# Will this change to a Trainium2 kernel pass its check?

The kernel runs 3 model parts in a row (tinystar, lstm, stablelm) on the 8 cores of one Trainium2 chip. It is written with Tile and Bass and kept as a source tree under src/, which a build step joins into one file. The check builds it, runs it in the instruction-level simulator with the race detector on, and compares the outputs with a reference. The source before the change passes.

## The change

~~~diff
--- a/src/duet.py
+++ b/src/duet.py
@@ -61,17 +61,14 @@
                 self.exchange.gather(sl.x[:], ls.first[:])
             if n == 3:
                 norm.power(lanes, c, sl)
-            if n == 5:
-                lanes.nc.gpsimd.memset(sl.qx[:], 0.0)
         with Section(lanes, "last_rows") as s:
             self.keys.turn(s, 32 - self.keys.next)
             self.stream.pump(s, 1)
             self.project(3)(s)
-        for px in sl.px:
-            lanes.nc.gpsimd.memset(px[:], 0.0)
         send_outputs()
         with Section(lanes, "decode") as s:
             d = attend.Decode(s, arena, c, sl)
+            d.prepare()
             for g in range(4):
                 d.scores(g)
             for g in range(4):
--- a/src/schedule.py
+++ b/src/schedule.py
@@ -38,11 +38,13 @@
     buffers = [*(t[:] for t in (*ts.kvall, *ls.xt, *ls.state, sl.x, sl.mixall, sl.y2all)), y0all[:, :, :], y1all[:, :, :]]
     vectors = lanes.dma("sl_vectors")
     with Exchange(tc, SENDS, buffers) as exchange:
-        tinystar.run(lanes, arena, c, ts, stream, exchange, ins)
-        with Section(lanes, "sl_small") as s:
-            stablelm_load.small(s, ins, sl, vectors)
-        with Section(lanes, "sl_columns") as s:
-            stablelm_load.columns(s, arena, c, sl, 4)
+        def between():
+            with Section(lanes, "sl_small") as s:
+                stablelm_load.small(s, ins, sl, vectors)
+        def before_last():
+            with Section(lanes, "sl_columns") as s:
+                stablelm_load.columns(s, arena, c, sl, 4)
+        tinystar.run(lanes, arena, c, ts, stream, exchange, ins, between, before_last)
         def send_outputs():
             exchange.gather(y0all[:, :, :], ls.y0[:])
             exchange.gather(y1all[:, :, :], ls.y1[:].rearrange("b s u -> b (s u)"))
--- a/src/stablelm/attend.py
+++ b/src/stablelm/attend.py
@@ -5,6 +5,11 @@
     def __init__(self, s, arena, c, p):
         self.s, self.nc, self.arena, self.c, self.p = s, s.lanes.nc, arena, c, p
         self.scored, self.turned, self.weighed, self.spreads, self.mixed, self.taken = ({} for _ in range(6))
+    def prepare(self):
+        s, p = self.s, self.p
+        for px in p.px:
+            s.dve.mark(self.nc.vector.memset(px[:], 0.0))
+        s.done(s.dve, *p.px)
     def scores(self, g):
         s, nc, p = self.s, self.nc, self.p
         ps = self.arena.bank(g)
--- a/src/stablelm/heads.py
+++ b/src/stablelm/heads.py
@@ -73,6 +73,7 @@
     return k
 def spread(s, arena, c, p, ready):
     nc = s.lanes.nc
+    n = s.dve.mark(nc.vector.memset(p.qx[:], 0.0))
     s.pe.wait(s.act, ready)
     for u, (lane, do) in enumerate(((s.dve, nc.vector.tensor_copy), (s.act, nc.scalar.copy))):
         ps = arena.bank16(6 + u)
@@ -81,6 +82,7 @@
             last = nc.tensor.transpose(ps[:, i * P:(i + 1) * P], p.qd[:, 2 * u + i, :], c.ident[:])
         k = s.pe.mark(last)
         lane.wait(s.pe, k)
+        lane.wait(s.dve, n)
         src = ps[:, 0:2 * P].rearrange("p (h b) -> p h b", b=BATCH)
         out = p.qx[:].rearrange("p b (h s) -> p s h b", s=2)
         for t in range(2):
--- a/src/stablelm/load.py
+++ b/src/stablelm/load.py
@@ -3,13 +3,12 @@
 from src.common.types import P, Alu
 from src.stablelm.config import BATCH, CHUNK, E, GROUPS, KT, OWN, PER
 def small(s, ins, p, lane):
-    act = s.lanes.nc.scalar
     for n, name in enumerate(("stablelm_g_a", "stablelm_b_a")):
-        s.load(lane, p.rows[n * KT:(n + 1) * KT, :], ins[name].rearrange("(r p) -> r p", p=P), engine=act)
+        s.load(lane, p.rows[n * KT:(n + 1) * KT, :], ins[name].rearrange("(r p) -> r p", p=P))
     for n, name in enumerate(("stablelm_b_q", "stablelm_b_k", "stablelm_b_v")):
-        s.load(lane, p.bias[:, n * OWN:(n + 1) * OWN], ins[name].rearrange("(o n) -> o n", o=1), engine=act)
+        s.load(lane, p.bias[:, n * OWN:(n + 1) * OWN], ins[name].rearrange("(o n) -> o n", o=1))
     for n, name in enumerate(("stablelm_cos", "stablelm_cos", "stablelm_sin", "stablelm_sin")):
-        s.load(lane, p.cs16[:, n, :], ins[name][0:1, :].partition_broadcast(P).rearrange("p o n -> p (o n)"), engine=act)
+        s.load(lane, p.cs16[:, n, :], ins[name][0:1, :].partition_broadcast(P).rearrange("p o n -> p (o n)"))
     s.done(lane, p.rows, p.bias, p.cs16)
 def columns(s, arena, c, p, bank):
     nc, n = s.lanes.nc, 2 * KT
--- a/src/tinystar/attend.py
+++ b/src/tinystar/attend.py
@@ -68,7 +68,8 @@
         s.pe.wait(s.act, self.keyed)
         s.pe.wait(s.dve, self.based[g])
         nc.tensor.matmul(ps, lhsT=p.kt[:, j, :], rhs=p.qt[:, g, first:], start=True, stop=False)
-        self.turned[g, j] = s.pe.mark(nc.tensor.matmul(ps[:, 0:P], lhsT=self.c.ident[:], rhs=p.maskt[:, j % 2, :], start=False, stop=True))
+        mask = p.maskt[:, j % 2].rearrange("p m n -> p (m n)")[:, 0:512 - first]
+        self.turned[g, j] = s.pe.mark(nc.tensor.matmul(ps, lhsT=self.c.ident[:], rhs=mask, start=False, stop=True))
         self.chunks.append(None)
     def weigh(self, g, j):
         s, p, n = self.s, self.p, 8 * g + j
--- a/src/tinystar/layers.py
+++ b/src/tinystar/layers.py
@@ -1,6 +1,6 @@
 from src.tinystar import attend, ffn, project, start
 from src.tinystar.config import E, LAYERS
-def run(lanes, arena, c, p, stream, exchange, ins):
+def run(lanes, arena, c, p, stream, exchange, ins, between, before_last):
     gap, vectors = start.run(lanes, arena, c, p, stream, ins)
     for l in range(LAYERS):
         project.run(lanes, arena, c, p, l)
@@ -11,5 +11,8 @@
         if l == 0:
             start.second_vectors(lanes, arena, c, p)
             lanes.nc.gpsimd.memset(p.qt[E:E + 1, :, :], 0.0)
+            between()
+        else:
+            before_last()
         ffn.run(lanes, arena, c, p, l, stream, ((1, 6), (1, 10))[l])
 
--- a/src/tinystar/load.py
+++ b/src/tinystar/load.py
@@ -9,8 +9,7 @@
     view = lambda name: ins[name][l, :, :].rearrange("(p k) n -> p k n", k=KT)
     return Load(p.wkv[l], (p.wkv[l][:, :, 0:E], view("tinystar_w_k")), (p.wkv[l][:, :, E:P], view("tinystar_w_v")))
 def vectors(s, ins, p, l, lane):
-    act = s.lanes.nc.scalar
-    load = lambda out, in_: s.load(lane, out, in_, engine=act)
+    load = lambda out, in_: s.load(lane, out, in_, engine=None if l else s.lanes.nc.scalar)
     for at, name in ((G_A, "g_a"), (B_A, "b_a"), (G_M, "g_m"), (B_M, "b_m")):
         load(p.vec16[l][:, at:at + KT], ins["tinystar_" + name][l, :].rearrange("(p k) -> p k", k=KT))
     load(p.vec16[l][:, B_UP:B_Q].rearrange("p (b k) -> p b k", k=KT), ins["tinystar_b_up"][l, :].rearrange("(b p k) -> p b k", p=P, k=KT))
--- a/src/tinystar/plan.py
+++ b/src/tinystar/plan.py
@@ -30,7 +30,9 @@
         self.hid = act.take("ts_hid", [P, FFN // P, P], BF16)
         const = arena.region("const", skip=2048)
         self.mask = const.take("ts_mask", [P, 2 * P], BF16)
-        self.maskt = const.take("ts_maskt", [P, 2, P], BF16)
+        late = arena.region("act", skip=43904)
+        assert act.at <= late.at
+        self.maskt = late.take("ts_maskt", [P, 2, 4, P], BF16)
         self.rows = [const.take(f"ts_rows{l}", [1, 2 * D], BF16) for l in range(LAYERS)]
         self.vrows = [const.take(f"ts_vrows{l}", [VECTORS - B_Q, P], BF16) for l in range(LAYERS)]
         self.vec16 = [const.take(f"ts_vec16{l}", [P, B_Q], BF16) for l in range(LAYERS)]
--- a/src/tinystar/start.py
+++ b/src/tinystar/start.py
@@ -3,10 +3,11 @@
 from src.common.types import F32, P, Alu
 from src.tinystar import load
 from src.tinystar.config import E, EPS, HALF, LAYERS, NEG, ROWS
-def constants(nc, p, gap):
+def gaps(nc, gap):
     for g in range(P // ROWS):
         nc.gpsimd.iota(gap[ROWS * g:ROWS * (g + 1), :], [[-128, 2], [-1, 8], [-8, 16]], base=0, channel_multiplier=8,
                        allow_small_or_imprecise_dtypes=True)
+def rows_beyond(nc, p):
     nc.gpsimd.memset(p.qt[E:P, :, :], 0.0)
     nc.gpsimd.memset(p.kt[E:P, :, :], 0.0)
     nc.gpsimd.memset(p.kt[E:E + 1, :, :], 1.0)
@@ -22,13 +23,15 @@
         last = nc.tensor.transpose(ps[:, j * P:(j + 1) * P], p.mask[:, j * P:(j + 1) * P], c.ident[:])
     n = s.pe.mark(last)
     s.act.wait(s.pe, n)
-    s.act.mark(nc.scalar.copy(p.maskt[:].rearrange("p j n -> p (j n)"), ps))
-    s.done(s.dve, gap, p.mask, c.core)
+    s.act.mark(nc.scalar.copy(p.maskt[:, :, 0, :], ps.rearrange("p (j n) -> p j n", n=P)))
+    s.dve.mark(nc.vector.memset(p.maskt[:, :, 1:4, :], 0.0))
+    s.done(s.dve, gap, p.mask, p.maskt, c.core)
     s.done(s.act, p.maskt, arena.pairs[3])
     s.done(s.pe, arena.pairs[3])
 def run(lanes, arena, c, p, stream, ins):
     nc = lanes.nc
     gap = arena.region("act", skip=36 * 1024).take("gap", [P, 2 * P], F32)
+    gaps(nc, gap)
     tokens, vectors = lanes.dma("tokens"), [lanes.dma(f"vectors{l}") for l in range(LAYERS)]
     with Section(lanes, "start") as s:
         load.first(s, ins, c, p, tokens)
@@ -45,7 +48,7 @@
         s.done(s.dve, arena.pairs[2])
     return gap, vectors
 def later(lanes, arena, c, p, ins, gap, vectors):
-    constants(lanes.nc, p, gap)
+    rows_beyond(lanes.nc, p)
     with Section(lanes, "masks") as s:
         masks(s, arena, c, p, gap)
         load.vectors(s, ins, p, 1, vectors[1])
~~~

## Review

The diff moves ts_maskt from the const region to the act region at skip 43904 with an assertion on act.at. This look at src/tinystar/plan.py asks what other tiles lie in act, at which offsets, and how large they are.

~~~text
$ cat -n src/tinystar/plan.py | sed -n '1,60p'
1	from src.common.stream import Slots
2	from src.common.types import BF16, F32, P
3	from src.tinystar.config import B_Q, D, E, FFN, GROUPS, JT, KT, LAYERS, VECTORS
4	class Plan:
5	    def __init__(self, arena):
6	        act = arena.region("act")
7	        self.x = [act.take(f"ts_x{h}", [P, D // 2], F32) for h in range(2)]
8	        self.kvall = [act.take("ts_kvall0", [P, 8, P], BF16)]
9	        self.wkv = [act.take("ts_wkv0", [P, KT, P], BF16)]
10	        act = arena.region("act", skip=12 * 1024)
11	        self.kvall.append(act.take("ts_kvall1", [P, 8, P], BF16))
12	        self.wkv.append(act.take("ts_wkv1", [P, KT, P], BF16))
13	        self.xn = act.take("ts_xn", [P, D], BF16)
14	        self.ht = act.take("ts_ht", [P, KT, P], BF16)
15	        self.qt = act.take("ts_qt", [P, GROUPS, 512], BF16)
16	        self.kt = act.take("ts_kt", [P, JT, P], BF16)
17	        self.kv = act.take("ts_kv", [P, P], BF16)
18	        self.vrow = act.take("ts_vrow", [P, JT, P], BF16)
19	        self.vt = act.take("ts_vt", [P, JT, E], BF16)
20	        self.st = act.take("ts_st", [P, 2, 6], F32)
21	        self.mv = act.take("ts_mv", [P, 2], F32)
22	        self.rstd = act.take("ts_rstd", [P, 1], F32)
23	        self.top = act.take("ts_top", [P, 12], BF16)
24	        self.pt = [act.take(f"ts_pt{i}", [P, 512], BF16) for i in range(4)]
25	        self.ones = act.take("ts_ones", [P, E], BF16)
26	        self.inv = act.take("ts_inv", [P, 4], F32)
27	        self.diag = act.take("ts_diag", [P, 4, P], BF16)
28	        self.wide = act.take("ts_wide", [E, 512], F32)
29	        self.mix = act.take("ts_mix", [P, KT, P], BF16)
30	        self.hid = act.take("ts_hid", [P, FFN // P, P], BF16)
31	        const = arena.region("const", skip=2048)
32	        self.mask = const.take("ts_mask", [P, 2 * P], BF16)
33	        self.maskt = const.take("ts_maskt", [P, 2, P], BF16)
34	        self.rows = [const.take(f"ts_rows{l}", [1, 2 * D], BF16) for l in range(LAYERS)]
35	        self.vrows = [const.take(f"ts_vrows{l}", [VECTORS - B_Q, P], BF16) for l in range(LAYERS)]
36	        self.vec16 = [const.take(f"ts_vec16{l}", [P, B_Q], BF16) for l in range(LAYERS)]
37	        self.vec = [const.take(f"ts_vec{l}", [P, VECTORS], F32) for l in range(LAYERS)]
38	        ring = arena.region("ring")
39	        self.slots = Slots([ring.take(f"ts_w{i}", [P, 6, D], BF16) for i in range(7)])
~~~

Lines 6 to 30 of plan.py show act tiles of tinystar; their byte sizes still need D, KT, GROUPS, JT, E and FFN. Following arena.region and take from plan.py, this look asks which files place tiles in the regions, with which skips, and how a region is defined.

~~~text
$ grep -rnE 'region\(|def take|^(B_Q|D|E|FFN|GROUPS|JT|KT|VECTORS|HALF|B_UP|G_A)[ ,=]|arena\.view|Arena\(' src
src/tinystar/config.py:3:KT = D // 128
src/tinystar/config.py:7:JT = 8
src/tinystar/config.py:8:HALF = D // 2
src/tinystar/config.py:9:GROUPS, PER = 3, 4
src/tinystar/config.py:11:G_A, B_A, G_M, B_M, B_UP, B_Q, B_KV = 0, 6, 12, 18, 24, 48, 60
src/tinystar/config.py:12:VECTORS = 61
src/tinystar/start.py:31:    gap = arena.region("act", skip=36 * 1024).take("gap", [P, 2 * P], F32)
src/tinystar/plan.py:6:        act = arena.region("act")
src/tinystar/plan.py:10:        act = arena.region("act", skip=12 * 1024)
src/tinystar/plan.py:31:        const = arena.region("const", skip=2048)
src/tinystar/plan.py:38:        ring = arena.region("ring")
src/schedule.py:30:    arena, lanes = Arena(nc), Lanes(tc)
src/common/arena.py:15:    def take(self, name, shape, dtype):
src/common/arena.py:31:    def region(self, name, skip=0):
src/common/stream.py:23:    def take(self):
src/common/consts.py:7:        region = arena.region("const")
src/common/consts.py:12:        scratch = arena.region("ring")
src/common/types.py:6:GROUPS = [list(range(CORES))]
src/lstm/config.py:2:KT = HID // 128
src/lstm/plan.py:5:        early = arena.region("act", skip=3072)
src/lstm/plan.py:7:        act = arena.region("act", skip=12 * 1024)
src/lstm/plan.py:19:        self.y0 = arena.region("act", skip=46080).take("y0", [P, FT * P], BF16)
src/lstm/plan.py:20:        const = arena.region("const", skip=11 * 1024)
src/lstm/plan.py:24:        self.w_in = arena.region("ring").take("ls_w_in", [P, KT, 4 * P], BF16)
src/lstm/plan.py:25:        self.w_back = arena.region("ring", skip=9 * 1024).take("ls_w_back", [P, KT, 4 * P], BF16)
src/lstm/plan.py:26:        self.h0 = [arena.region("ring", skip=(8 + 9 * i) * 1024).take(f"ls_h0{i}", [SEQS, HID // 2], BF16) for i in range(2)]
src/lstm/plan.py:27:        late = arena.region("ring", skip=62 * 1024)
src/stablelm/config.py:2:HALF = D // 2
src/stablelm/config.py:3:KT = D // 128
src/stablelm/config.py:6:GROUPS, PER = 4, 32
src/stablelm/plan.py:7:        const = arena.region("const", skip=14 * KB + 512)
src/stablelm/plan.py:16:        raw = arena.region("raw")
src/stablelm/plan.py:18:        self.w.append(arena.region("ring", skip=54 * KB).take("sl_wv", [P, KT, OWN], BF16))
src/stablelm/plan.py:19:        self.w_o = arena.region("ring", skip=9 * KB).take("sl_w_o", [P, KT, OWN], BF16)
src/stablelm/plan.py:20:        keys = arena.region("keys")
src/stablelm/plan.py:22:        self.values = [arena.region(name, skip=skip).take(f"sl_v{i}", [P, CHUNK, RUN], BF16) for i, (name, skip) in enumerate(VALUES)]
src/stablelm/plan.py:23:        early = arena.region("act")
src/stablelm/plan.py:30:        early = arena.region("act", skip=3 * KB)
src/stablelm/plan.py:35:        self.xn = arena.region("act", skip=43904).take("sl_xn", [P, HALF], BF16)
src/stablelm/plan.py:36:        late = arena.region("act", skip=12 * KB)
(42 lines in all)
~~~

The previous result placed lstm y0 at act 46080, gap at 36864 and stablelm xn at 43904. The diff moves loads of p.rows, p.bias and p.cs16 into layer 0. This look at src/stablelm/plan.py asks where those tiles, px, qx and sl_columns' outputs lie.

~~~text
$ cat -n src/stablelm/plan.py | sed -n '1,64p'
1	from src.common.types import BF16, F32, P
2	from src.stablelm.config import BATCH, CHUNK, GROUPS, HALF, HEADS, KT, OWN, PER, ROT, RUN
3	KB = 1024
4	VALUES = (("ring", 18 * KB), ("ring", 27 * KB), ("ring", 36 * KB), ("ring", 45 * KB), ("raw", 0), ("raw", 8 * KB), ("ring", 54 * KB), ("ring", 0))
5	class Plan:
6	    def __init__(self, arena):
7	        const = arena.region("const", skip=14 * KB + 512)
8	        self.rows = const.take("sl_rows", [2 * KT, P], BF16)
9	        self.vec = const.take("sl_vec", [P, 2 * KT], F32)
10	        self.bias = const.take("sl_bias", [1, 3 * OWN], BF16)
11	        self.cs16 = const.take("sl_cs16", [P, 4, ROT], BF16)
12	        self.cs = const.take("sl_cs", [P, 4, ROT], F32)
13	        self.stack = const.take("sl_stack", [P, OWN // HEADS], BF16)
14	        self.place = const.take("sl_place", [P, PER], F32)
15	        self.quarter = const.take("sl_quarter", [P, GROUPS], F32)
16	        raw = arena.region("raw")
17	        self.w = [raw.take(f"sl_w{n}", [P, KT, OWN], BF16) for n in "qk"]
18	        self.w.append(arena.region("ring", skip=54 * KB).take("sl_wv", [P, KT, OWN], BF16))
19	        self.w_o = arena.region("ring", skip=9 * KB).take("sl_w_o", [P, KT, OWN], BF16)
20	        keys = arena.region("keys")
21	        self.keys = [keys.take(f"sl_k{i}", [P, CHUNK, RUN], BF16) for i in range(BATCH // CHUNK)]
22	        self.values = [arena.region(name, skip=skip).take(f"sl_v{i}", [P, CHUNK, RUN], BF16) for i, (name, skip) in enumerate(VALUES)]
23	        early = arena.region("act")
24	        self.x = early.take("sl_x", [P, 8, P], BF16)
25	        self.xown = early.take("sl_xown", [P, OWN], BF16)
26	        self.st = early.take("sl_st", [P, 2, 6], F32)
27	        self.mv = early.take("sl_mv", [P, 2], F32)
28	        self.rstd = early.take("sl_rstd", [P, 1], F32)
29	        self.stat = early.take("sl_stat", [P, 8, GROUPS], F32)
30	        early = arena.region("act", skip=3 * KB)
31	        self.qkv = early.take("sl_qkv", [P, 3 * OWN], F32)
32	        self.rot = early.take("sl_rot", [P, 2, 8 * 2 * ROT], F32)
33	        self.qd = early.take("sl_qd", [P, HEADS, P], BF16)
34	        self.qx = early.take("sl_qx", [P, BATCH, 8], BF16)
35	        self.xn = arena.region("act", skip=43904).take("sl_xn", [P, HALF], BF16)
36	        late = arena.region("act", skip=12 * KB)
37	        self.turned = late.take("sl_turned", [P, GROUPS, P], F32)
38	        self.weights = late.take("sl_weights", [P, GROUPS, P], BF16)
39	        self.px = [late.take(f"sl_px{g}", [P, PER, 2, 8], BF16) for g in range(GROUPS)]
40	        self.y2all = late.take("sl_y2all", [P, 8, OWN], BF16)
41	        self.ht = arena.region("act", skip=26112).take("sl_ht", [P, KT, P], BF16)
42	        late = arena.region("act", skip=26112)
43	        self.m1 = late.take("sl_m1", [P, HEADS, P], BF16)
44	        self.mix32 = late.take("sl_mix32", [P, OWN], F32)
45	        self.mixb = late.take("sl_mixb", [P, OWN], BF16)
46	        self.mixt = [late.take(f"sl_mixt{i}", [P, 2, P // 2], BF16) for i in range(2)]
47	        self.y2 = late.take("sl_y2", [P, OWN], BF16)
48	        self.conv = late.take("sl_conv", [P, 2, P], F32)
49	        self.mixall = late.take("sl_mixall", [P, 8, 2, P], BF16)
~~~

The earlier grep for regions shows lstm tiles in act at 3072, 12288 and 46080 and in const at 11264. This look at src/lstm/plan.py asks which of their bytes meet ts_maskt at act 43904, or the small stablelm tiles.

~~~text
$ cat -n src/lstm/plan.py | sed -n '1,36p'
1	from src.common.types import BF16, F32, P
2	from src.lstm.config import FT, HID, KT, PER, SEQS, STEPS
3	class Plan:
4	    def __init__(self, arena):
5	        early = arena.region("act", skip=3072)
6	        self.xt = [early.take(f"ls_xt{n}", [P, 8, FT * PER], BF16) for n in range(STEPS)]
7	        act = arena.region("act", skip=12 * 1024)
8	        self.state = [act.take(f"ls_state{i}", [P, 2, KT, SEQS], BF16) for i in range(4)]
9	        self.h0t = act.take("ls_h0t", [P, KT, SEQS], BF16)
10	        self.xs = [act.take(f"ls_xs{i}", [P, 2, FT, SEQS], BF16) for i in range(4)]
11	        self.xown = act.take("ls_xown", [P, STEPS, SEQS], BF16)
12	        self.send = [act.take(f"ls_send{i}", [P, SEQS], BF16) for i in range(2)]
13	        self.cell = [act.take(f"ls_cell{i}", [P, SEQS], F32) for i in range(2)]
14	        self.gate = act.take("ls_gate", [P, 4, SEQS], F32)
15	        self.prod = act.take("ls_prod", [P, 2, SEQS], F32)
16	        self.xsend = act.take("ls_xsend", [P, STEPS, FT, PER], BF16)
17	        self.yt = act.take("ls_yt", [P, 2, SEQS], BF16)
18	        self.y1 = act.take("ls_y1", [SEQS, STEPS, P], BF16)
19	        self.y0 = arena.region("act", skip=46080).take("y0", [P, FT * P], BF16)
20	        const = arena.region("const", skip=11 * 1024)
21	        self.w_own = const.take("ls_w_own", [P, KT, P], BF16)
22	        self.b_in = const.take("ls_b_in", [1, 4 * P], BF16)
23	        self.b_own = const.take("ls_b_own", [P, 1], F32)
24	        self.w_in = arena.region("ring").take("ls_w_in", [P, KT, 4 * P], BF16)
25	        self.w_back = arena.region("ring", skip=9 * 1024).take("ls_w_back", [P, KT, 4 * P], BF16)
26	        self.h0 = [arena.region("ring", skip=(8 + 9 * i) * 1024).take(f"ls_h0{i}", [SEQS, HID // 2], BF16) for i in range(2)]
27	        late = arena.region("ring", skip=62 * 1024)
28	        self.c0 = late.take("ls_c0", [SEQS, P], BF16)
29	        self.b_row = late.take("ls_b_row", [1, P], BF16)
30	        self.first = late.take("ls_first", [P, P], BF16)
~~~

Tile overlap in this kernel depends on how a region and take compute addresses, as the region grep pointed to src/common/arena.py lines 15 and 31. This look asks whether take rounds sizes, how regions are bounded, and how the act and const regions lie.

~~~text
$ cat -n src/common/arena.py | sed -n '1,55p'
1	from src.common.types import BF16, F32, P, U8
2	KB = 1024
3	SIZES = {F32: 4, BF16: 2, U8: 1}
4	REGIONS = {
5	    "const": (0, 17 * KB),
6	    "act": (17 * KB, 47616),
7	    "ring": (17 * KB + 47616, 63 * KB),
8	    "raw": (80 * KB + 47616, 16 * KB),
9	    "keys": (96 * KB + 47616, 64 * KB),
10	}
11	END = 160 * KB + 47616
12	class Region:
13	    def __init__(self, arena, name, start, size):
14	        self.arena, self.name, self.at, self.end = arena, name, start, start + size
15	    def take(self, name, shape, dtype):
16	        size = SIZES[dtype]
17	        for n in shape[1:]:
18	            size *= n
19	        at = self.at
20	        self.at += -(-size // 32) * 32
21	        assert self.at <= self.end, f"{name} ends {self.at - self.end} bytes behind region {self.name}"
22	        return self.arena.place(name, shape, dtype, at)
23	class Arena:
24	    def __init__(self, nc):
25	        self.nc = nc
26	        self.base = -(-nc.sbuf_base // 32) * 32
27	        self.slab = nc.alloc_sbuf_tensor("arena", [P, END + 32], U8)
28	        self.pairs = [nc.alloc_psum_tensor(f"banks{2 * i}{2 * i + 1}", [P, 1024], F32) for i in range(4)]
29	    def place(self, name, shape, dtype, at):
30	        return self.nc.alloc_sbuf_tensor_at(name, list(shape), dtype, offset=self.base + at)
31	    def region(self, name, skip=0):
32	        start, size = REGIONS[name]
33	        return Region(self, name, start + skip, size - skip)
34	    def bank(self, i, n=1):
35	        first = i % 2 * 512
36	        return self.pairs[i // 2][:, first:first + 512 * n]
37	    def bank16(self, i, n=1):
38	        return self.bank(i, n).bitcast(BF16)
~~~

Those pages show maskt at act 43904 ends at 45952 (2 x 4 x 128 x 2 bytes), below y0 at 46080, sharing bytes with sl_xn. Open: section ordering, lost waits on px and qx, queue order, shared banks. Where is Section defined, and who opens sections or starts gathers?

~~~text
$ grep -rnE 'class |Section\(|\.gather\(|def (done|mark|wait|load|dma)|maskt|critical' src
src/duet.py:5:class Duet:
src/duet.py:55:        with Section(lanes, "wait") as s:
src/duet.py:61:                self.exchange.gather(sl.x[:], ls.first[:])
src/duet.py:66:        with Section(lanes, "last_rows") as s:
src/duet.py:73:        with Section(lanes, "decode") as s:
src/duet.py:92:            self.exchange.gather(sl.mixall[:, :, :, half * 64:half * 64 + 64], sl.mixt[half][:], "R p u b -> S p R u b")
src/duet.py:94:        self.exchange.gather(sl.y2all[:], sl.y2[:])
src/tinystar/layers.py:7:        exchange.gather(p.kvall[l][:], p.kv[:])
src/tinystar/start.py:25:    s.act.mark(nc.scalar.copy(p.maskt[:].rearrange("p j n -> p (j n)"), ps))
src/tinystar/start.py:27:    s.done(s.act, p.maskt, arena.pairs[3])
src/tinystar/start.py:33:    with Section(lanes, "start") as s:
src/tinystar/start.py:49:    with Section(lanes, "masks") as s:
src/tinystar/start.py:54:    with Section(lanes, "vectors") as s:
src/tinystar/start.py:58:class Arrived:
src/tinystar/project.py:52:    with Section(lanes, f"project{l}") as s:
src/tinystar/plan.py:4:class Plan:
src/tinystar/plan.py:33:        self.maskt = const.take("ts_maskt", [P, 2, P], BF16)
src/tinystar/ffn.py:45:    with Section(lanes, f"out{l}") as s:
src/tinystar/ffn.py:54:    with Section(lanes, f"ffn{l}") as s:
src/tinystar/attend.py:5:class Attend:
src/tinystar/attend.py:71:        self.turned[g, j] = s.pe.mark(nc.tensor.matmul(ps[:, 0:P], lhsT=self.c.ident[:], rhs=p.maskt[:, j % 2, :], start=False, stop=True))
src/tinystar/attend.py:130:        s.done(s.pe, p.qt, p.kt, p.kvall[self.l], p.vrow, p.vt, p.top, p.mask, p.maskt, self.c.ident, *p.pt, b01, b23, b45, b67)
src/tinystar/attend.py:135:    with Section(lanes, f"attend{l}") as s:
src/tinystar/load.py:45:def loads(ins, p, l):
src/tinystar/out.py:4:class Out:
src/tinystar/out.py:9:    with Section(lanes, "round") as s:
src/schedule.py:42:        with Section(lanes, "sl_small") as s:
src/schedule.py:44:        with Section(lanes, "sl_columns") as s:
src/schedule.py:47:            exchange.gather(y0all[:, :, :], ls.y0[:])
src/schedule.py:48:            exchange.gather(y1all[:, :, :], ls.y1[:].rearrange("b s u -> b (s u)"))
src/common/arena.py:12:class Region:
src/common/arena.py:23:class Arena:
src/common/stream.py:2:class Load:
src/common/stream.py:8:class Slots:
src/common/stream.py:15:    def load(self, view):
src/common/stream.py:26:class Stream:
src/common/order.py:1:class Lane:
src/common/order.py:4:    def mark(self, inst, by=1):
src/common/order.py:8:    def wait(self, other, n):
src/common/order.py:12:    def wait_self(self):
(63 lines in all)
~~~

Section is not in the lines shown, but Lane sits in src/common/order.py line 1. What do done, load, mark and wait in that file do, which engine does a load take with engine None, and how is an entry to a section ordered?

~~~text
$ cat -n src/common/order.py | sed -n '1,80p'
1	class Lane:
2	    def __init__(self, engine, sem):
3	        self.engine, self.sem, self.n, self.seen = engine, sem, 0, {}
4	    def mark(self, inst, by=1):
5	        inst.then_inc(self.sem, by)
6	        self.n += by
7	        return self.n
8	    def wait(self, other, n):
9	        if n > self.seen.get(other, 0):
10	            self.engine.wait_ge(other.sem, n)
11	            self.seen[other] = n
12	    def wait_self(self):
13	        self.wait(self, self.n)
14	class Lanes:
15	    def __init__(self, tc):
16	        nc = tc.nc
17	        self.tc, self.nc = tc, nc
18	        self.pe = Lane(nc.tensor, tc.alloc_semaphore("lane_pe"))
19	        self.act = Lane(nc.scalar, tc.alloc_semaphore("lane_act"))
20	        self.dve = Lane(nc.vector, tc.alloc_semaphore("lane_dve"))
21	        self.pool = Lane(nc.gpsimd, tc.alloc_semaphore("lane_pool"))
22	        self.sp = Lane(nc.sync, None)
23	        self.dmas = []
24	    def dma(self, name):
25	        lane = Lane(None, self.tc.alloc_semaphore(name))
26	        self.dmas.append(lane)
27	        return lane
28	class Section:
29	    def __init__(self, lanes, name):
30	        self.lanes, self.name, self.keys, self.credits, self.arrivals = lanes, name, {}, {}, {}
31	        self.pe, self.act, self.dve, self.pool, self.sp = lanes.pe, lanes.act, lanes.dve, lanes.pool, lanes.sp
32	    def _all(self):
33	        return [self.pe, self.act, self.dve, self.pool, self.sp, *self.lanes.dmas]
34	    def __enter__(self):
35	        for lane in self._all():
36	            lane.n, lane.seen = 0, {}
37	        self.guard = self.lanes.tc.tile_critical(name=self.name, done=self.keys)
38	        self.guard.__enter__()
39	        return self
40	    def done(self, lane, *tensors, at=None):
41	        self.keys.setdefault((lane.sem, lane.n if at is None else at), []).extend(t[:] for t in tensors)
42	    def give(self, what, lane, n=None):
43	        self.credits.setdefault(what, []).append((lane, lane.n if n is None else n))
44	    def claim(self, lane, *what):
45	        for one in what:
46	            for other, n in self.credits.pop(one, ()):
47	                lane.wait(other, n)
48	    def arrived(self, lane, tensor):
49	        if tensor.name in self.arrivals:
50	            lane.wait(*self.arrivals[tensor.name])
51	    def load(self, lane, out, in_, *tensors, engine=None):
52	        n = lane.mark((engine or self.lanes.nc.sync).dma_start(out=out, in_=in_), 16)
53	        if tensors:
54	            self.done(lane, *tensors)
55	        return n
56	    def __exit__(self, *args):
57	        if args[0] is None:
58	            for lane in self._all():
59	                if lane.n:
60	                    self.keys.setdefault((lane.sem, lane.n), [])
61	        return self.guard.__exit__(*args)
~~~

The section list names start.py lines 33, 49 and 54. This look asks what the start section waits for, when later runs, and what orders gap, maskt and the vectors loads.

~~~text
$ cat -n src/tinystar/start.py | sed -n '1,80p'
1	from src.common import norm
2	from src.common.order import Section
3	from src.common.types import F32, P, Alu
4	from src.tinystar import load
5	from src.tinystar.config import E, EPS, HALF, LAYERS, NEG, ROWS
6	def constants(nc, p, gap):
7	    for g in range(P // ROWS):
8	        nc.gpsimd.iota(gap[ROWS * g:ROWS * (g + 1), :], [[-128, 2], [-1, 8], [-8, 16]], base=0, channel_multiplier=8,
9	                       allow_small_or_imprecise_dtypes=True)
10	    nc.gpsimd.memset(p.qt[E:P, :, :], 0.0)
11	    nc.gpsimd.memset(p.kt[E:P, :, :], 0.0)
12	    nc.gpsimd.memset(p.kt[E:E + 1, :, :], 1.0)
13	    nc.gpsimd.memset(p.ones[:], 1.0)
14	def masks(s, arena, c, p, gap):
15	    nc = s.lanes.nc
16	    s.dve.mark(nc.vector.tensor_scalar(gap[:], gap[:], c.core[:, 0:1], 0.0, Alu.add, Alu.is_ge))
17	    s.dve.wait_self()
18	    n = s.dve.mark(nc.vector.tensor_scalar(p.mask[:], gap[:], 1.0, -NEG, Alu.subtract, Alu.mult))
19	    s.pe.wait(s.dve, n)
20	    ps = arena.bank16(6)[:, 0:2 * P]
21	    for j in range(2):
22	        last = nc.tensor.transpose(ps[:, j * P:(j + 1) * P], p.mask[:, j * P:(j + 1) * P], c.ident[:])
23	    n = s.pe.mark(last)
24	    s.act.wait(s.pe, n)
25	    s.act.mark(nc.scalar.copy(p.maskt[:].rearrange("p j n -> p (j n)"), ps))
26	    s.done(s.dve, gap, p.mask, c.core)
27	    s.done(s.act, p.maskt, arena.pairs[3])
28	    s.done(s.pe, arena.pairs[3])
29	def run(lanes, arena, c, p, stream, ins):
30	    nc = lanes.nc
31	    gap = arena.region("act", skip=36 * 1024).take("gap", [P, 2 * P], F32)
32	    tokens, vectors = lanes.dma("tokens"), [lanes.dma(f"vectors{l}") for l in range(LAYERS)]
33	    with Section(lanes, "start") as s:
34	        load.first(s, ins, c, p, tokens)
35	        stream.pump(s, 2)
36	        load.vectors(s, ins, p, 0, vectors[0])
37	        s.dve.wait(tokens, tokens.n)
38	        for h in range(2):
39	            s.dve.mark(nc.vector.tensor_copy(p.x[h][:], p.xn[:, h * HALF:(h + 1) * HALF]))
40	        s.dve.wait_self()
41	        norm.stats(s, [x[:] for x in p.x], p, EPS)
42	        s.done(s.dve, p.xn, *p.x)
43	        load.vector_columns(s, arena, c, p, 0, 4, vectors[0])
44	        s.done(s.pe, arena.pairs[2], c.ident)
45	        s.done(s.dve, arena.pairs[2])
46	    return gap, vectors
47	def later(lanes, arena, c, p, ins, gap, vectors):
48	    constants(lanes.nc, p, gap)
49	    with Section(lanes, "masks") as s:
50	        masks(s, arena, c, p, gap)
51	        load.vectors(s, ins, p, 1, vectors[1])
52	        s.done(s.pe, p.mask, c.ident)
53	def second_vectors(lanes, arena, c, p):
54	    with Section(lanes, "vectors") as s:
55	        load.vector_columns(s, arena, c, p, 1, 5, Arrived())
56	        s.done(s.pe, arena.pairs[2], c.ident)
57	        s.done(s.dve, arena.pairs[2])
58	class Arrived:
59	    n = 0
~~~

The mask matmul at attend.py line 71 now covers 512 - first columns instead of 128, with columns beyond 128 from zeroed maskt rows. This look asks what first is and what else reads, waits on or declares maskt.

~~~text
$ cat -n src/tinystar/attend.py | sed -n '30,109p'
30	    def score(self, n):
31	        s, nc, p, (g, m) = self.s, self.nc, self.p, self.order[n]
32	        if n >= 2:
33	            s.pe.wait(s.dve, self.topped[n - 2])
34	        lhs = p.qt[:, g, m * P:(m + 1) * P]
35	        keys = p.kvall[self.l][:].rearrange("p r (j i) -> p j r i", i=16)
36	        nj = 2 * m + 2
37	        for b in range(0, nj, 4):
38	            tiles, last = min(4, nj - b), b + 4 >= nj
39	            out = self.arena.bank(b // 4 if m > 1 else 2)
40	            nc.tensor.matmul(out[:, 0:tiles * P], lhsT=lhs, rhs=keys[:, b:b + tiles], start=True, stop=not last)
41	        self.scored[n] = s.pe.mark(nc.tensor.matmul(out[:, (tiles - 2) * P:tiles * P], lhsT=self.c.ident[:], rhs=p.mask[:], start=False, stop=True))
42	    def top(self, n):
43	        s, (g, m) = self.s, self.order[n]
44	        s.dve.wait(s.pe, self.scored[n])
45	        ps = self.arena.bank(0, 2) if m > 1 else self.arena.bank(2)
46	        col = self.p.top[:, 4 * g + m:4 * g + m + 1]
47	        self.topped[n] = s.dve.mark(self.nc.vector.reduce_max(col, ps[:, 0:(2 * m + 2) * P], axis=Axis.X, negate=True))
48	    def chunk(self):
49	        n = len(self.chunks)
50	        if n >= 2:
51	            self.s.pe.wait(*self.chunks[n - 2])
52	        return self.arena.bank(4 + n % 2)
53	    def base(self, g):
54	        s, nc, p = self.s, self.nc, self.p
55	        ps = self.chunk()[E:E + 1, :]
56	        s.pe.wait(s.dve, self.topped[4 * g + 3])
57	        for m in range(4):
58	            last = nc.tensor.matmul(ps[:, m * P:(m + 1) * P], lhsT=p.top[:, 4 * g + m:4 * g + m + 1], rhs=self.c.ident[:], start=m == 0,
59	                                    stop=m == 3, skip_group_check=True)
60	        n = s.pe.mark(last)
61	        s.dve.wait(s.pe, n)
62	        self.based[g] = s.dve.mark(nc.vector.tensor_copy(p.qt[E:E + 1, g, :], ps))
63	        self.chunks.append((s.dve, self.based[g]))
64	    def turn(self, g, j):
65	        s, nc, p = self.s, self.nc, self.p
66	        first = j // 2 * P
67	        ps = self.chunk()[:, 0:512 - first]
68	        s.pe.wait(s.act, self.keyed)
69	        s.pe.wait(s.dve, self.based[g])
70	        nc.tensor.matmul(ps, lhsT=p.kt[:, j, :], rhs=p.qt[:, g, first:], start=True, stop=False)
71	        self.turned[g, j] = s.pe.mark(nc.tensor.matmul(ps[:, 0:P], lhsT=self.c.ident[:], rhs=p.maskt[:, j % 2, :], start=False, stop=True))
72	        self.chunks.append(None)
73	    def weigh(self, g, j):
74	        s, p, n = self.s, self.p, 8 * g + j
75	        bank = 4 + (len(self.chunks) - 1) % 2
76	        s.act.wait(s.pe, self.turned[g, j])
77	        if n >= 4:
78	            s.act.wait(s.pe, self.mixed[divmod(n - 4, 8)])
79	        cols = 512 - j // 2 * P
80	        self.weighed[g, j] = s.act.mark(self.nc.scalar.activation(p.pt[n % 4][:, 0:cols], self.arena.bank(bank)[:, 0:cols], Act.Exp))
81	        self.chunks[-1] = (s.act, self.weighed[g, j])
82	    def mix(self, g, j):
83	        s, nc, p, n = self.s, self.nc, self.p, 8 * g + j
84	        s.pe.wait(s.act, self.weighed[g, j])
85	        if j == 0:
86	            s.pe.wait(s.act, self.valued)
87	            if g >= 2:
88	                s.pe.wait(s.dve, self.ended[g - 2])
89	            if g:
90	                s.pe.wait(s.dve, self.inverted[g - 1])
91	        first, weights = j // 2, p.pt[n % 4]
92	        out = self.arena.bank(6 + g % 2)[0:E, first * P:]
93	        nc.tensor.matmul(out, lhsT=p.vt[:, j, :], rhs=weights[:, 0:512 - first * P], start=j == 0, stop=j == JT - 1, skip_group_check=True)
94	        for m in range(first, 4):
95	            last = nc.tensor.matmul(self.arena.bank(3)[:, m:m + 1], lhsT=weights[:, (m - first) * P:(m - first + 1) * P], rhs=p.ones[:, 0:1],
96	                                    start=j == 0 and m == 0, stop=j == JT - 1, skip_group_check=True)
97	        self.mixed[g, j] = s.pe.mark(last)
98	    def invert(self, g):
99	        s, nc, p = self.s, self.nc, self.p
100	        s.dve.wait(s.pe, self.mixed[g, JT - 1])
101	        self.inverted[g] = s.dve.mark(nc.vector.reciprocal(p.inv[:], self.arena.bank(3)[:, 0:4]))
102	        if g:
103	            s.dve.wait(s.pe, self.rowed[g - 1])
104	        s.dve.wait_self()
105	        for m in range(4):
106	            n = s.dve.mark(nc.vector.tensor_scalar(p.diag[:, m, :], self.c.ident[:], p.inv[:, m:m + 1], None, Alu.mult))
107	        self.diagonal = n
108	    def divide(self, g):
109	        s, nc, p = self.s, self.nc, self.p
~~~

Lines 25 to 28 of start.py release maskt from the scalar engine, and turn in attend.py shows no explicit wait for it before line 71; matmul widths agree. The section list names ffn.py lines 45 and 54; what do those sections write, in which banks and in which act tiles?

~~~text
$ cat -n src/tinystar/ffn.py | sed -n '1,75p'
1	from src.common import norm
2	from src.common.order import Section
3	from src.common.types import P, Act, Alu
4	from src.tinystar.config import B_M, B_UP, D, EPS, FFN, G_M, HALF, KT
5	from src.tinystar.project import normed
6	UP_BANKS = (4, 5, 0, 1, 4, 5)
7	def residual(s, arena, c, p, l, lhs, weights, row, ready):
8	    nc, n = s.lanes.nc, 6 * len(weights)
9	    for h in range(2):
10	        cols, out = slice(h * HALF, (h + 1) * HALF), arena.bank(2 + h)[:, 0:HALF]
11	        for k in range(n):
12	            ready(k)
13	            s.arrived(s.pe, weights[k // 6])
14	            nc.tensor.matmul(out, lhsT=lhs[:, k, :], rhs=weights[k // 6][:, k % 6, cols], start=k == 0, stop=False)
15	        bias = p.rows[l][:, row + cols.start:row + cols.stop]
16	        m = s.pe.mark(nc.tensor.matmul(out, lhsT=c.ones[:, 0:P], rhs=bias, start=False, stop=True))
17	        s.dve.wait(s.pe, m)
18	        s.dve.mark(nc.vector.tensor_tensor(p.x[h][:], p.x[h][:], out, Alu.add))
19	        s.dve.wait_self()
20	        s.dve.mark(nc.vector.bn_stats(p.st[:, h, :], p.x[h][:]))
21	def up(s, arena, p, l, weights, tiles):
22	    nc, groups = s.lanes.nc, []
23	    for g, bank in enumerate(UP_BANKS):
24	        if g >= 4:
25	            s.pe.wait(s.act, groups[g - 4])
26	        for i in range(4):
27	            t = 4 * g + i
28	            w = weights[t // 6][:, :, t % 6::6]
29	            for k in range(KT):
30	                s.pe.wait(*tiles[k])
31	                last = nc.tensor.matmul(arena.bank(bank)[:, i * P:(i + 1) * P], lhsT=w[:, k, :], rhs=p.ht[:, k, :], start=k == 0, stop=k == KT - 1)
32	            if i == 3 or t % 6 == 5:
33	                n = s.pe.mark(last)
34	            if t % 6 == 5:
35	                p.slots.free(s, weights[t // 6])
36	        s.act.wait(s.pe, n)
37	        for i in range(4):
38	            t = 4 * g + i
39	            n = s.act.mark(nc.scalar.activation(p.hid[:, t, :], arena.bank(bank)[:, i * P:(i + 1) * P], Act.Gelu_apprx_tanh,
40	                                                bias=p.vec[l][:, B_UP + t:B_UP + t + 1]))
41	        groups.append(n)
42	    return groups
43	def run(lanes, arena, c, p, l, stream, loads):
44	    pairs = arena.pairs
45	    with Section(lanes, f"out{l}") as s:
46	        w_o = p.slots.take()
47	        residual(s, arena, c, p, l, p.mix, [w_o], 0, lambda k: None)
48	        p.slots.free(s, w_o)
49	        stream.pump(s, loads[0])
50	        norm.finish_stats(s, p, EPS)
51	        s.done(s.pe, p.mix, p.rows[l], c.ones, pairs[1])
52	        s.done(s.dve, pairs[1], *p.x)
53	    norm.power(lanes, c, p)
54	    with Section(lanes, f"ffn{l}") as s:
55	        tiles = normed(s, arena, c, p, l, G_M, B_M)
56	        s.done(s.dve, p.mv, p.xn)
57	        ups = [p.slots.take() for _ in range(4)]
58	        groups = up(s, arena, p, l, ups, tiles)
59	        s.done(s.pe, p.ht, p.xn, pairs[0], pairs[2], pairs[3])
60	        s.done(s.act, p.ht, p.hid, p.vec[l], pairs[0], pairs[2], pairs[3])
61	        stream.pump(s, loads[1])
62	        downs = [p.slots.take() for _ in range(4)]
63	        residual(s, arena, c, p, l, p.hid, downs, D, lambda k: s.pe.wait(s.act, groups[k // 4]))
64	        p.slots.free(s, *downs)
65	        s.done(s.pe, p.hid, p.rows[l], pairs[1], c.ident, c.ones)
66	        norm.finish_stats(s, p, EPS)
67	        s.done(s.dve, p.ht, p.vec[l], pairs[1], pairs[3], *p.x)
~~~

The lines of order.py show how the kernel states its own waits inside a section. The diff moves px and qx zeroing to the vector engine inside sections. Which lanes write px after prepare, and do they wait for the memset?

~~~text
$ cat -n src/stablelm/attend.py | sed -n '1,75p'
1	from src.common.types import P, Act, Alu, Axis
2	from src.stablelm.config import CHUNK, E, GROUPS, HEADS, OWN, PER, SCALE
3	from src.stablelm.heads import regroup
4	class Decode:
5	    def __init__(self, s, arena, c, p):
6	        self.s, self.nc, self.arena, self.c, self.p = s, s.lanes.nc, arena, c, p
7	        self.scored, self.turned, self.weighed, self.spreads, self.mixed, self.taken = ({} for _ in range(6))
8	    def scores(self, g):
9	        s, nc, p = self.s, self.nc, self.p
10	        ps = self.arena.bank(g)
11	        for b in range(g * PER, (g + 1) * PER):
12	            keys = p.keys[b // CHUNK]
13	            for pair in range(2):
14	                at = (2 * (b % PER) + pair) * 8
15	                last = nc.tensor.matmul(ps[:, at:at + 8], lhsT=keys[:, b % CHUNK, pair * P:(pair + 1) * P], rhs=p.qx[:, b, :],
16	                                        start=at == 0, stop=at == 504, skip_group_check=True)
17	        self.scored[g] = s.pe.mark(last)
18	        s.done(s.pe, p.qx, self.arena.pairs[g // 2], *p.keys[2 * g:2 * g + 2])
19	    def rows(self, g):
20	        s, nc, p = self.s, self.nc, self.p
21	        s.dve.wait(s.pe, self.scored[g])
22	        src = self.arena.bank(g).rearrange("p (b r h s) -> p h r s b", r=2, h=HEADS, s=2)
23	        out = p.turned[:, g, :].rearrange("p (r s k) -> p r s k", r=2, s=2)
24	        for h in range(HEADS):
25	            rows = slice(h * PER, (h + 1) * PER)
26	            s.dve.mark(nc.vector.transpose(out[rows], src[rows, h]))
27	        s.done(s.dve, self.arena.pairs[g // 2])
28	    def top(self, g):
29	        s, nc, p = self.s, self.nc, self.p
30	        base = p.stat[:, 1, g:g + 1]
31	        s.dve.wait_self()
32	        s.dve.mark(nc.vector.reduce_max(base, p.turned[:, g, :], axis=Axis.X))
33	        s.dve.wait_self()
34	        self.turned[g] = s.dve.mark(nc.vector.tensor_scalar(base, base, p.stat[:, 0, g:g + 1], -SCALE, Alu.max, Alu.mult))
35	    def weigh(self, g):
36	        s, nc, p = self.s, self.nc, self.p
37	        col = lambda i: p.stat[:, i, g:g + 1]
38	        s.act.wait(s.dve, self.turned[g])
39	        s.act.mark(nc.scalar.activation(p.weights[:, g, :], p.turned[:, g, :], Act.Exp, bias=col(1), scale=SCALE, accum_out=col(3)))
40	        self.weighed[g] = s.act.mark(nc.scalar.activation(col(2), col(0), Act.Exp, bias=col(1), scale=SCALE))
41	    def spread(self, g):
42	        s, nc, p = self.s, self.nc, self.p
43	        col = lambda i: p.stat[:, i, g:g + 1]
44	        s.dve.wait(s.act, self.weighed[g])
45	        s.dve.mark(nc.vector.tensor_tensor(col(4), col(3), col(2), Alu.add))
46	        s.dve.wait_self()
47	        s.dve.mark(nc.vector.reciprocal(col(4), col(4)))
48	        s.dve.wait_self()
49	        s.dve.mark(nc.vector.tensor_scalar(p.weights[:, g, :], p.weights[:, g, :], col(4), None, Alu.mult))
50	        s.dve.mark(nc.vector.tensor_tensor(col(5), col(2), col(4), Alu.mult))
51	        s.dve.wait_self()
52	        src = p.weights[:, g, :].rearrange("p (r s k) -> p r s k", r=2, s=2)
53	        out = p.px[g][:].rearrange("p b r (h s) -> p h r s b", s=2)
54	        for h in range(HEADS):
55	            rows = slice(h * PER, (h + 1) * PER)
56	            self.spreads[g] = s.dve.mark(nc.vector.transpose(out[rows, h], src[rows]))
57	        s.done(s.act, p.turned, p.stat, p.weights)
58	        s.done(s.dve, p.turned, p.stat, p.weights, p.px[g])
59	    def mix(self, g):
60	        s, nc, p = self.s, self.nc, self.p
61	        s.claim(s.pe, 4 + g)
62	        s.pe.wait(s.dve, self.spreads[g])
63	        ps = self.arena.bank(4 + g)[:, 0:8 * PER]
64	        for b in range(g * PER, (g + 1) * PER):
65	            values, at = p.values[b // CHUNK], b % PER * 8
66	            s.arrived(s.pe, values)
67	            for pair in range(2):
68	                last = nc.tensor.matmul(ps[:, at:at + 8], lhsT=values[:, b % CHUNK, pair * P:(pair + 1) * P], rhs=p.px[g][:, b % PER, pair, :],
69	                                        start=at == 0 and pair == 0, stop=b % PER == PER - 1 and pair == 1, skip_group_check=True)
70	        n = s.pe.mark(last)
71	        src = ps.rearrange("p (b h s) -> p s h b", h=HEADS, s=2)
72	        counts = []
73	        for t, (lane, do) in enumerate(((s.act, nc.scalar.copy), (s.dve, nc.vector.tensor_copy))):
74	            lane.wait(s.pe, n)
75	            rows = slice(t * E, (t + 1) * E)
~~~

Spread at attend.py lines 44 to 56 runs on the vector engine behind wait_self, so it follows the px memset; ffn.py shows no act tile beyond hid. The moved sl_small and sl_columns sections remain: what do they write, wait on and release in src/stablelm/load.py?

~~~text
$ cat -n src/stablelm/load.py | sed -n '1,45p'
1	import concourse.bass as bass
2	from src.common.stream import Load
3	from src.common.types import P, Alu
4	from src.stablelm.config import BATCH, CHUNK, E, GROUPS, KT, OWN, PER
5	def small(s, ins, p, lane):
6	    act = s.lanes.nc.scalar
7	    for n, name in enumerate(("stablelm_g_a", "stablelm_b_a")):
8	        s.load(lane, p.rows[n * KT:(n + 1) * KT, :], ins[name].rearrange("(r p) -> r p", p=P), engine=act)
9	    for n, name in enumerate(("stablelm_b_q", "stablelm_b_k", "stablelm_b_v")):
10	        s.load(lane, p.bias[:, n * OWN:(n + 1) * OWN], ins[name].rearrange("(o n) -> o n", o=1), engine=act)
11	    for n, name in enumerate(("stablelm_cos", "stablelm_cos", "stablelm_sin", "stablelm_sin")):
12	        s.load(lane, p.cs16[:, n, :], ins[name][0:1, :].partition_broadcast(P).rearrange("p o n -> p (o n)"), engine=act)
13	    s.done(lane, p.rows, p.bias, p.cs16)
14	def columns(s, arena, c, p, bank):
15	    nc, n = s.lanes.nc, 2 * KT
16	    ps = arena.bank16(bank)[:, 0:n]
17	    k = s.pe.mark(nc.tensor.transpose(ps, p.rows[:], c.ident[0:n, 0:n]))
18	    s.dve.mark(nc.vector.tensor_copy(p.cs[:], p.cs16[:]))
19	    for h in range(2):
20	        rows = slice(h * E, (h + 1) * E)
21	        s.dve.mark(nc.vector.tensor_copy(p.stack[rows, :], c.ident[rows, rows]))
22	    s.dve.mark(nc.vector.memset(p.quarter[:], 0.0))
23	    s.dve.wait_self()
24	    s.dve.mark(nc.vector.tensor_scalar(p.cs[:, 2, :], p.cs[:, 2, :], -1.0, None, Alu.mult))
25	    for g in range(GROUPS):
26	        rows = slice(g * PER, (g + 1) * PER)
27	        s.dve.mark(nc.vector.tensor_copy(p.place[rows, :], c.ident[rows, rows]))
28	        s.dve.mark(nc.vector.memset(p.quarter[rows, g:g + 1], 1.0))
29	    s.dve.wait(s.pe, k)
30	    s.dve.mark(nc.vector.tensor_copy(p.vec[:], ps))
31	    s.done(s.pe, p.rows, arena.pairs[bank // 2])
32	    s.done(s.dve, p.vec, p.cs, p.cs16, p.stack, p.place, p.quarter, c.ident, arena.pairs[bank // 2])
33	def cache(tensors, src):
34	    chunk = lambda i: src[CHUNK * i:CHUNK * (i + 1)].rearrange("b h (hi lo) e -> (h hi) b (lo e)", lo=4)
35	    return [Load(t, (t[:], chunk(i))) for i, t in enumerate(tensors)]
36	def weights(ins, p):
37	    view = lambda name: ins["stablelm_w_" + name].rearrange("(k p) n -> p k n", p=P)
38	    return [Load(t, (t[:], view(name))) for t, name in zip((*p.w, p.w_o), "qkvo")]
39	def own_input(s, c, p, lane):
40	    src = p.x[:].rearrange("b (q r) n -> b q (r n)", r=2)[:, bass.ds(c.pid % 4, 1), :]
41	    s.load(lane, p.xown[:], src.rearrange("b q n -> b (q n)"), p.xown, p.x)
~~~

Lines 14 to 32 of src/stablelm/load.py answered: columns has its cross-engine wait on the transpose (line 29), writes const tiles and bank 4, and releases both. Not read: the rest of heads.py spread, the stream code and layers.py, so the qx release and queue order stay partly open. Does the changed kernel pass the check?

## Verdict

1. The change moves ts_maskt to act 43904 and widens it, starts the gap iota earlier, moves px and qx zeroing to the vector engine, moves sl_small and sl_columns into tinystar, and moves loads to the sync queue.
2. Memory: maskt takes 2 x 4 x 128 x 2 = 2048 bytes, ending at 45952, below y0 at 46080 (lstm/plan.py:19). The plan.py assertion keeps hid below it. It shares bytes with sl_xn (stablelm/plan.py:35), likely written much later. The gap shares bytes with later tinystar tiles, likely hid.
3. maskt has two writers, act on row 0 and vector on rows 1 to 3, in disjoint bytes. The changed masks section lists it under both. The wide matmul adds zeros beyond column 128, with width 512 - first on both sides.
4. px: order.py:12 makes wait_self cover the memset, and attend.py:44-56 writes px on the vector engine after it. The PE waits for spreads at line 62.
5. qx: both writers now wait for n in the diff. The release of qx in heads.py was not read and stays open; the old copies likely needed it too.
6. columns waits at load.py:29 and releases bank 4 at lines 31-32, so out1 and ffn1 are likely ordered.
7. Weightiest is a sync queue cycle: the moved loads carry no explicit waits, and sl_small stands before ffn0's pump. The stream code was not read, so this stays open but unlikely.

Forecast: passes.

## The check

~~~text
tile_stack_tinystar_lstm_stablelm.py: 32 modules, 1449 lines
Relative error of output 0 in the simulator: 4.693e-03
Relative error of output 1 in the simulator: 4.931e-03
Relative error of output 2 in the simulator: 6.080e-03
1 passed
~~~

## What the pass rests on

The check passed, with output errors of at most 6.080e-03. The hunk in src/stablelm/heads.py was seen in the diff, but the lines around it were left unread before. Do the lines around spread order the qx copies after the memset only through lane.wait(s.dve, n), and how is qx released?

~~~text
$ cat -n src/stablelm/heads.py | sed -n '30,108p'
30	        bias = p.bias[:, n * OWN:(n + 1) * OWN]
31	        last = nc.tensor.matmul(ps, lhsT=c.ones[:, 0:P], rhs=bias, start=False, stop=True, skip_group_check=True)
32	        s.done(s.pe, p.w[n], at=s.pe.mark(last))
33	    lane, do = (s.dve, nc.vector.tensor_copy) if part else (s.act, nc.scalar.copy)
34	    lane.wait(s.pe, s.pe.n)
35	    cols = slice(0, 2 * OWN) if part == 0 else slice(2 * OWN, 3 * OWN)
36	    s.give(6 + part, lane, lane.mark(do(p.qkv[:, cols], arena.bank(6 + part)[:, 0:cols.stop - cols.start])))
37	    s.done(s.pe, p.ht, p.bias, c.ones, arena.pairs[3])
38	    s.done(lane, p.qkv, arena.pairs[3])
39	def rotate(s, p):
40	    nc = s.lanes.nc
41	    x = p.qkv[:, 0:2 * OWN].rearrange("p (h t r) -> p h t r", h=2 * HEADS, r=ROT)[:, :, 0:2, :]
42	    a, b = (p.rot[:, i, :].rearrange("p (h t r) -> p h t r", t=2, r=ROT) for i in range(2))
43	    s.dve.mark(nc.vector.tensor_tensor(a, x, p.cs[:, 0:2, :].unsqueeze(1).to_broadcast([P, 2 * HEADS, 2, ROT]), Alu.mult))
44	    for t in range(2):
45	        one = p.cs[:, 2 + t:3 + t, :].to_broadcast([P, 2 * HEADS, ROT])
46	        s.dve.mark(nc.vector.tensor_tensor(b[:, :, t, :], x[:, :, 1 - t, :], one, Alu.mult))
47	    s.dve.wait_self()
48	    n = s.dve.mark(nc.vector.tensor_tensor(x, a, b, Alu.add))
49	    s.dve.wait_self()
50	    q, k = p.qkv[:, 0:OWN], p.qkv[:, OWN:2 * OWN]
51	    s.dve.mark(nc.vector.tensor_tensor(k, q, k, Alu.mult))
52	    s.dve.wait_self()
53	    s.dve.mark(nc.vector.tensor_reduce(p.stat[:, 7, :], k.rearrange("p (h e) -> p h e", e=E), axis=Axis.X, op=Alu.add))
54	    s.act.wait(s.dve, n)
55	    for t in range(2):
56	        n = s.act.mark(nc.scalar.copy(p.qd[:, :, t * E:(t + 1) * E], q.rearrange("p (h e) -> p h e", e=E)))
57	    s.done(s.dve, p.qkv, p.rot, p.cs)
58	    s.done(s.act, p.qkv, p.qd)
59	    return n
60	def regroup(s, p, ps, values, out, picks, rows=slice(0, P)):
61	    nc, n = s.lanes.nc, rows.stop - rows.start
62	    spread = p.conv[:, picks, 0:n].rearrange("p (c j) -> p c j", j=PER)
63	    cols = n // PER
64	    first = rows.start // PER
65	    wide = values[:, first:first + cols].unsqueeze(2).to_broadcast([P, cols, PER])
66	    k = s.dve.mark(nc.vector.tensor_tensor(spread, wide, p.place[:].unsqueeze(1).to_broadcast([P, cols, PER]), Alu.mult))
67	    s.pe.wait(s.dve, k)
68	    k = s.pe.mark(nc.tensor.matmul(ps[rows, 0:GROUPS], lhsT=p.conv[:, picks, 0:n], rhs=p.quarter[:], start=True, stop=True))
69	    s.dve.wait(s.pe, k)
70	    k = s.dve.mark(nc.vector.tensor_copy(out[rows], ps[rows, 0:GROUPS]))
71	    s.done(s.pe, p.conv, p.quarter)
72	    s.done(s.dve, p.conv, p.place, p.stat)
73	    return k
74	def spread(s, arena, c, p, ready):
75	    nc = s.lanes.nc
76	    n = s.dve.mark(nc.vector.memset(p.qx[:], 0.0))
77	    s.pe.wait(s.act, ready)
78	    for u, (lane, do) in enumerate(((s.dve, nc.vector.tensor_copy), (s.act, nc.scalar.copy))):
79	        ps = arena.bank16(6 + u)
80	        s.claim(s.pe, 6 + u)
81	        for i in range(2):
82	            last = nc.tensor.transpose(ps[:, i * P:(i + 1) * P], p.qd[:, 2 * u + i, :], c.ident[:])
83	        k = s.pe.mark(last)
84	        lane.wait(s.pe, k)
85	        lane.wait(s.dve, n)
86	        src = ps[:, 0:2 * P].rearrange("p (h b) -> p h b", b=BATCH)
87	        out = p.qx[:].rearrange("p b (h s) -> p s h b", s=2)
88	        for t in range(2):
89	            rows = slice(t * E, (t + 1) * E)
90	            lane.mark(do(out[rows, t, 2 * u:2 * u + 2], src[rows]))
91	        s.give(6 + u, lane)
92	        s.done(lane, p.qx, arena.pairs[3])
93	    s.claim(s.pe, 6)
94	    s.dve.wait_self()
95	    s.give(6, s.dve, regroup(s, p, arena.bank(6), p.stat[:, 7, :], p.stat[:, 0, :], 0))
96	    s.done(s.pe, p.qd, c.ident, arena.pairs[3])
~~~

Line 92 of src/stablelm/heads.py releases qx from both lanes, and line 85 is the wait of the scalar copies for the memset on the vector engine; the scalar engine's last vector wait, at line 54, takes an earlier count. What does the check report with line 85 removed?

Line 85 of src/stablelm/heads.py makes both copy lanes wait for count n of the vector lane, at which the memset of sl_qx from line 76 is complete. The scalar lane writes heads 2 and 3 of the same tile. Its wait at line 84 covers transposes that follow the scalar copies into sl_qd (line 77); those copies follow the vector add at line 48, not the memset. Without line 85 the memset and the scalar copies into sl_qx are unordered, so the race detector should report a data race.

~~~diff
--- a/src/stablelm/heads.py
+++ b/src/stablelm/heads.py
@@ -82,7 +82,6 @@
             last = nc.tensor.transpose(ps[:, i * P:(i + 1) * P], p.qd[:, 2 * u + i, :], c.ident[:])
         k = s.pe.mark(last)
         lane.wait(s.pe, k)
-        lane.wait(s.dve, n)
         src = ps[:, 0:2 * P].rearrange("p (h b) -> p h b", b=BATCH)
         out = p.qx[:].rearrange("p b (h s) -> p s h b", s=2)
         for t in range(2):
~~~

Data race: the race detector stops the run with a RaceCondition on sl_qx between the vector memset and a copy, likely the scalar one, in the section that calls spread.

~~~text
tile_stack_tinystar_lstm_stablelm.py: 32 modules, 1448 lines
E   concourse.bass_interp.WorkerRaceCondition: Worker process crashed during simulation: 1 (exit code 1), 2 (exit code 1), 3 (exit code 1), 4 (exit code 1), 5 (exit code 1), 6 (exit code 1), 7 (exit code 1), 8 (exit code 1)
E   Worker 1 raised bass_rust.RaceCondition: Single-core race (core 0)
E   WRITE(timed_kernel/sl_qx_213) without proper synchronization with prior op WRITE(timed_kernel/sl_qx_213) which is Activation instruction #197, but this WRITE is only synchronized with Activation instructions through #194.
E   Prior Instruction I-3122 : ACT TensorCopy wait:S[DMAHOSTGEN3_88]>=64 out=[dt.bfloat16@timed_kernel/sl_qx_213_set+4:[[1024, 64], [2, 2], [8, 128]]] in=[dt.bfloat16@banks67_set+1024:[[2048, 64], [1, 256]]]  update:S[lane_act]++1 layer=timed_kernel
E   Current Instruction I-3112 : DVE Memset out=[dt.uint32@timed_kernel/sl_qx_213_set:[[512, 128], [1, 512]]] mode=Const constant=0  update:S[lane_dve]++1 layer=timed_kernel
E   Prior WRITE AP: PhysicalAccessPattern(ap=[[1024, 64], [2, 2], [8, 128]], offset=4, dtype=dt.bfloat16, dynamic_ap_info=None, memref='timed_kernel/sl_qx_213', memsetref='timed_kernel/sl_qx_213_set', shape_register=None, bass_ap=None)
E   Current WRITE AP: PhysicalAccessPattern(ap=[[512, 128], [1, 512]], offset=0, dtype=dt.uint32, dynamic_ap_info=None, memref='timed_kernel/sl_qx_213', memsetref='timed_kernel/sl_qx_213_set', shape_register=None, bass_ap=None)
E   Shadow view of prior WRITE:1678
E   Shadow view of current WRITE:1679
E   Prior Instruction Traceback:
E     File "test_sim_stack_tinystar_lstm_stablelm.py", line 1161, in test_tile_stack_tinystar_lstm_stablelm
E       _rtest()
E     File "test_sim_stack_tinystar_lstm_stablelm.py", line 867, in test_tile_stack_tinystar_lstm_stablelm
E       _ret = tile_stack_tinystar_lstm_stablelm_kernel(tc, ins, outs)
E     File "src/main.py:9, in tile_stack_tinystar_lstm_stablelm_kernel
E       schedule__run(tc, ins, outs)
E     File "src/schedule.py:55, in schedule__run
E       duet__Duet(lanes, arena, c, ls, sl, keys, stream, exchange).run(ts.x, send_outputs)
E     File "src/duet.py:59, in run
E       lstm_steps__run(lanes, arena, c, ls, n, self.exchange, pieces)
E     File "src/lstm/steps.py:23, in lstm_steps__run
E       piece(s)
E     File "src/duet.py:39, in spread
E       stablelm_heads__spread(s, self.arena, self.c, self.sl, n)
E     File "src/stablelm/heads.py:89, in stablelm_heads__spread
E       lane.mark(do(out[rows, t, 2 * u:2 * u + 2], src[rows]))
E   Current Instruction Traceback:
E     File "test_sim_stack_tinystar_lstm_stablelm.py", line 1161, in test_tile_stack_tinystar_lstm_stablelm
E       _rtest()
E     File "test_sim_stack_tinystar_lstm_stablelm.py", line 867, in test_tile_stack_tinystar_lstm_stablelm
E       _ret = tile_stack_tinystar_lstm_stablelm_kernel(tc, ins, outs)
E     File "src/main.py:9, in tile_stack_tinystar_lstm_stablelm_kernel
E       schedule__run(tc, ins, outs)
E     File "src/schedule.py:55, in schedule__run
E       duet__Duet(lanes, arena, c, ls, sl, keys, stream, exchange).run(ts.x, send_outputs)
E     File "src/duet.py:59, in run
E       lstm_steps__run(lanes, arena, c, ls, n, self.exchange, pieces)
E     File "src/lstm/steps.py:23, in lstm_steps__run
E       piece(s)
E     File "src/duet.py:39, in spread
...
E     File "src/stablelm/heads.py:76, in stablelm_heads__spread
E       n = s.dve.mark(nc.vector.memset(p.qx[:], 0.0))
E   caused by RuntimeError: in instruction I-3112: OpDebugInfo(OpDebugInfoData { op_name: None, tensorizer_id: None, filename: Some("tile_stack_tinystar_lstm_stablelm.py"), lineno: Some(492), bass_funcname: Some("stablelm_heads__spread"), kernel_name: Some("test_tile_stack_tinystar_lstm_stablelm:timed_kernel"), 
E   (The other workers' errors are in this exception's `raised`, and on stderr.)
1 failed
~~~

## Why

The changed kernel passed. In spread (src/stablelm/heads.py) the vector engine zeroes sl_qx at line 76 and marks count n on lane_dve; line 85 makes both copy lanes wait for n before they write the tile. With line 85 removed, worker 1 raised RaceCondition on sl_qx, between the vector Memset of line 76 and a scalar TensorCopy (line 89 of that version). That run dropped the wait for both lanes and named only a scalar copy, so it does not isolate the vector copies. The placement of ts_maskt, the px memset, the moved sections and the loads on the sync queue were not broken separately, and the runs do not isolate them.

In these runs the kernel held with the zeroing of sl_qx ordered ahead of the scalar copies into it, and failed with that order gone.

Read before the verdict: src/tinystar/plan.py:1-60, src/stablelm/plan.py:1-64, src/lstm/plan.py:1-36, src/common/arena.py:1-55, src/common/order.py:1-80, src/tinystar/start.py:1-80, src/tinystar/attend.py:30-109, src/tinystar/ffn.py:1-75, src/stablelm/attend.py:1-75, src/stablelm/load.py:1-45.
